# Will this change to a Trainium2 kernel pass its check?

The kernel runs 3 model parts in a row (aimv2, helium, llama1b) on the 8 cores of one Trainium2 chip. It is written with Tile and Bass and kept as a source tree under src/, which a build step joins into one file. The check builds it, runs it in the instruction-level simulator with the race detector on, and compares the outputs with a reference. The source before the change passes.

## The change

~~~diff
--- a/src/aimv2/close.py
+++ b/src/aimv2/close.py
@@ -1,6 +1,6 @@
 from concourse import mybir
 from src.aimv2 import config, output
-from src.common import consts, pe
+from src.common import consts, evac, pe
 ALU = mybir.AluOpType
 ACT = mybir.ActivationFunctionType
 def reduce(nc, A, L, R, h, p):
@@ -30,10 +30,11 @@
                                     start=True, stop=True)
         n[c] = bank, L.pe.up(last)
     for c, (bank, at) in n.items():
-        L.pe.hold(nc.vector, at)
-        at = L.dve.up(nc.vector.tensor_copy(out=A[f"a_rows{h}"][:, 0, c * 512:(c + 1) * 512], in_=A.f32(bank)[0:32, :]))
-        R.free(bank, L.dve)
-    L.dve.hold(nc.vector, at)
+        L.pe.hold(nc.vector if c else nc.scalar, at)
+        evac.copy(nc, L, "dve" if c else "act", A[f"a_rows{h}"][:, 0, c * 512:(c + 1) * 512], A.f32(bank)[0:32, :])
+        R.free(bank, L.dve if c else L.act)
+    L.act.hold(nc.vector, L.act.n)
+    L.dve.hold(nc.vector, L.dve.n)
     L.dve.up(nc.vector.tensor_copy(out=A[f"a_rows{h}"][:, 1, :], in_=A[f"a_rows{h}"][:, 0, :]))
-    L.dve.last(A[f"a_rows{h}"])
+    L.ends(A, act=f"a_rows{h}", dve=f"a_rows{h}")
 
--- a/src/aimv2/stages.py
+++ b/src/aimv2/stages.py
@@ -5,7 +5,6 @@
 from src.common import norms, pe
 from src.helium import angles, fold
 from src.helium import loads as h_loads
-from src.llama1b import cache
 from src.llama1b import loads as l_loads
 def attention(K):
     with K.section("aimv2_attention") as (nc, A, L, W, R):
@@ -31,8 +30,7 @@
             s = projection.project(nc, A, L, R, g, n)
             if g == 0:
                 L.pe.hold(nc.sync, A.ready["a_mixS", 0][1])
-                for name in ("q", "k"):
-                    h_loads.raw(nc, A, W, K.ins, name)
+                h_loads.raw(nc, A, W, K.ins, "q")
         pe.warm(nc, A, L, 2)
         n = projection.factor(nc, A, L, R, A["a_sq"], A["a_rs"][:, :], s, 1024, config.EPS)
         for h in range(2):
@@ -55,8 +53,6 @@
         hidden.down(nc, A, L, R, h, p, 0)
         if h == 0:
             fold.chunks(nc, A, L, W, "k", range(4 * p, 4 * p + 4))
-        else:
-            cache.pairs(nc, A, L, W, "K", p)
         L.ends(A, pe=f"a_wd a_hid{h}")
     send(K, h, p)
 def first_up(K):
@@ -65,8 +61,8 @@
             hidden.up(nc, A, L, R, h, m)
             if m == 1:
                 L.pe.hold(nc.sync, L.pe.n)
-                h_loads.raw(nc, A, W, K.ins, "v")
-                h_loads.output(nc, A, W, K.ins)
+                for name in ("k", "v"):
+                    h_loads.raw(nc, A, W, K.ins, name)
         L.ends(A, pe="a_wg a_wu a_hmT0 a_hmT1", act="a_sil0 a_sil1", dve="a_sil1 a_hid1")
 def second_up(K):
     with K.section("aimv2_up1") as (nc, A, L, W, R):
@@ -74,13 +70,17 @@
             hidden.up(nc, A, L, R, 1, m)
             if m == 1:
                 L.pe.hold(nc.sync, L.pe.n)
-                l_loads.cache(nc, A, W, K.ins, "K")
+                h_loads.output(nc, A, W, K.ins)
             fold.chunks(nc, A, L, W, "v", range(4 * m - 4, 4 * m))
         nc.scalar.preload_act_table_set(norms.TABLES)
         for p in range(2):
             s = closing.reduce(nc, A, L, R, 0, p)
         pe.warm(nc, A, L, 2)
         closing.norm(nc, A, L, R, 0, s)
+        L.dve.hold(nc.sync, L.dve.n)
+        l_loads.side(nc, A, W, K.ins, "v")
+        l_loads.side(nc, A, W, K.ins, "k")
+        l_loads.weights(nc, A, W, K.ins)
         L.ends(A, pe="a_wg a_wu a_hmT1 a_rp00 a_rp01 a_sq0 ones consts", act="a_sil1 a_y0 a_sq0 a_rs0 eps",
                dve="a_y0 a_rs0 a_x1")
     K.X.move(K.A["a_uT0"][:, :, :, :], K.A["a_u0"][:, :, :], repeat="R p k t -> S p R k t")
@@ -89,8 +89,7 @@
         for p in range(2):
             s = closing.reduce(nc, A, L, R, 1, p)
         L.pe.hold(nc.sync, L.pe.n)
-        l_loads.side(nc, A, W, K.ins, "v")
-        l_loads.side(nc, A, W, K.ins, "k")
+        l_loads.cache(nc, A, W, K.ins, "K")
         closing.norm(nc, A, L, R, 1, s)
         L.ends(A, pe="a_rp10 a_rp11 a_sq1 ones consts", act="a_y1 a_sq1 a_rs1 eps", dve="a_y1 a_rs1 a_x1")
     K.X.move(K.A["a_uT1"][:, :, :, :], K.A["a_u1"][:, :, :], repeat="R p k t -> S p R k t")
--- a/src/common/layout.py
+++ b/src/common/layout.py
@@ -1,14 +1,12 @@
 REGIONS = (
-    (("a_x", "a_hs", "a_hT", "a_wq", "a_wk", "a_wv", "a_qT", "a_kT", "a_v", "a_p", "a_pT", "a_mixT"),
-     ("a_yp00", "a_yp01", "a_yp10", "a_yp11", "a_sil0", "a_sil1", "a_hid0", "a_hid1", "l_K2", "l_V", "l_w")),
-    (("a_wo",),
-     ("l_KT", "l_wo")),
+    (("a_x", "a_hs", "a_hT", "a_wq", "a_wk", "a_wv", "a_qT", "a_kT", "a_v", "a_mixT"),
+     ("a_sil0", "a_sil1", "a_hid0", "a_hid1", "l_K2", "l_V", "l_w")),
+    (("a_p",), ("a_yp00", "a_yp01"), ("a_rows0",)),
+    (("a_pT",), ("a_yp10", "a_yp11"), ("a_rows1",)),
+    (("a_wo",), ("l_KT", "l_wo")),
     (("h_wq", "h_wk", "h_wv"),
      ("h_qb", "h_t2", "h_qr", "h_p0", "h_p1", "h_p2", "l_wk", "l_pT", "l_dg", "l_vx", "l_M", "l_kn", "l_a", "l_b")),
-    (("l_K",),
-     ("h_pT0", "h_pT1", "h_pT2", "l_p", "a_rows0")),
-    (("a_wg", "a_wu", "a_wd"),
-     ("l_V2", "l_yp", "l_qk", "l_v", "a_rows1"),
-     ("l_y2",)),
+    (("l_K",), ("h_pT1", "h_pT2", "l_p")),
+    (("a_wg", "a_wu", "a_wd"), ("l_V2", "l_yp", "l_qk", "l_v"), ("l_y2",)),
 )
 
--- a/src/helium/stages.py
+++ b/src/helium/stages.py
@@ -30,7 +30,7 @@
     with K.section("helium_scout") as (nc, A, L, W, R):
         projection.scout(nc, A, L, R)
         L.pe.hold(nc.sync, L.pe.n)
-        l_loads.weights(nc, A, W, K.ins)
+        l_loads.cache(nc, A, W, K.ins, "V")
     K.X.move(K.A["h_x3A"][:, :, :, :], K.A["h_x3"][:, :, :], repeat="R p n t -> S p R n t")
 def output(K, i):
     with K.section(f"helium_output{i}") as (nc, A, L, W, R):
--- a/src/llama1b/stages.py
+++ b/src/llama1b/stages.py
@@ -8,9 +8,13 @@
 def constants(K):
     with K.section("llama1b_constants") as (nc, A, L, W, R):
         cache.constants(nc, A, L)
-def keys(K, pairs):
+def pairs(K):
+    with K.section("llama1b_pairs") as (nc, A, L, W, R):
+        for c in range(2):
+            cache.pairs(nc, A, L, W, "K", c)
+def keys(K, which):
     with K.section("llama1b_keys") as (nc, A, L, W, R):
-        for a in pairs:
+        for a in which:
             cache.turn(nc, A, L, R, a, "dve" if a % 2 else "act", 0)
 def values(K):
     with K.section("llama1b_values") as (nc, A, L, W, R):
@@ -25,7 +29,6 @@
     with K.section("llama1b_gain") as (nc, A, L, W, R):
         projections.gain(nc, A, L)
         L.dve.hold(nc.sync, 1)
-        loads.cache(nc, A, W, K.ins, "V")
         loads.output(nc, A, W, K.ins)
 def project(K):
     with K.section("llama1b_project") as (nc, A, L, W, R):
--- a/src/schedule.py
+++ b/src/schedule.py
@@ -17,41 +17,44 @@
         aimv2.second_up(K)
         aimv2.down(K, 1, 0)
         aimv2.down(K, 1, 1)
+        aimv2.rows(K, 0)
         helium.project(K, 0)
         helium.turn(K, 0)
         aimv2.close(K)
         helium.weights(K, 0)
-        llama.keys(K, range(0, 4))
-        aimv2.rows(K, 0)
         helium.mix(K, 0)
         llama.merge(K)
-        llama.keys(K, range(4, 8))
+        llama.pairs(K)
         aimv2.rows(K, 1)
+        llama.keys(K, range(0, 4))
         helium.scout(K)
         helium.send(K, 0)
         helium.project(K, 1)
         llama.gain(K)
         helium.turn(K, 1)
+        llama.project(K)
         aimv2.result(K, 0)
         aimv2.result(K, 1)
-        llama.project(K)
+        llama.keys(K, range(4, 8))
         helium.weights(K, 1)
+        llama.weights(K)
         helium.weights(K, 2)
-        llama.weights(K)
         helium.mix(K, 1)
         llama.values(K)
         llama.mix(K)
         helium.mix(K, 2)
+        store(K, outs[0][:, :].rearrange("(i p) n -> p i n", p=128), K.A["a_y0A"][:, :, :])
         llama.output(K)
         for i in range(3):
             helium.output(K, i)
+            if i:
+                store_block(K, outs, i - 1)
         llama.total(K)
-        results(K, outs)
-def results(K, outs):
-    nc, A = K.nc, K.A
+        store_block(K, outs, 2)
+        store(K, outs[2][:, :], K.A["l_y2"][:, :])
+def store(K, out, src):
     with K.tc.If(K.pid == 0):
-        nc.sync.dma_start(out=outs[0][:, :].rearrange("(i p) n -> p i n", p=128), in_=A["a_y0A"][:, :, :])
-        for i in range(3):
-            nc.sync.dma_start(out=outs[1][i * 128:(i + 1) * 128, :], in_=A[f"h_y1A{i}"][:, :, :].rearrange("p r n -> p (r n)"))
-        nc.sync.dma_start(out=outs[2][:, :], in_=A["l_y2"][:, :])
+        K.nc.sync.dma_start(out=out, in_=src)
+def store_block(K, outs, i):
+    store(K, outs[1][i * 128:(i + 1) * 128, :], K.A[f"h_y1A{i}"][:, :, :].rearrange("p r n -> p (r n)"))
 
~~~

## Review

The change moves loads, evacuations, tile regions and stage order. This look lists the files of the source tree: which files hold the layout, the load helpers, the semaphore ladder and the stages that the change touches?

~~~text
$ wc -l src/*
    1 src/NAME
   38 src/aimv2/attend.py
   38 src/aimv2/close.py
   26 src/aimv2/config.py
   52 src/aimv2/front.py
   32 src/aimv2/loads.py
   43 src/aimv2/mlp.py
   35 src/aimv2/norm.py
   53 src/aimv2/output.py
   25 src/aimv2/qkv.py
  109 src/aimv2/stages.py
  206 src/build.py
   35 src/common/arena.py
   31 src/common/consts.py
    3 src/common/dtypes.py
    7 src/common/evac.py
   31 src/common/exchange.py
   30 src/common/kit.py
   34 src/common/lanes.py
   13 src/common/layout.py
   21 src/common/norms.py
   17 src/common/pe.py
   15 src/common/ring.py
   14 src/common/softmax.py
   23 src/common/stream.py
   16 src/helium/angles.py
   58 src/helium/attend.py
   17 src/helium/config.py
   21 src/helium/fold.py
   16 src/helium/loads.py
   24 src/helium/output.py
   29 src/helium/qkv.py
   25 src/helium/rope.py
   39 src/helium/stages.py
   33 src/llama1b/cache.py
   14 src/llama1b/config.py
   20 src/llama1b/loads.py
   32 src/llama1b/mix.py
   37 src/llama1b/output.py
   24 src/llama1b/project.py
   48 src/llama1b/rope.py
   36 src/llama1b/scores.py
   49 src/llama1b/stages.py
   14 src/main.py
   56 src/schedule.py
 1540 total
~~~

The list shows src/common/arena.py and src/common/layout.py for placement and src/common/lanes.py for counts. This look opens the arena: how are tiles placed in a region?

~~~text
$ cat -n src/common/arena.py | sed -n '1,35p'
1	from src.common import layout
2	from src.common.dtypes import BF, F32
3	BASE = 16512
4	def width(shape, dtype):
5	    n = 2 if dtype == BF else 4
6	    for s in shape[1:]:
7	        n *= s
8	    return (n + 31) // 32 * 32
9	class Arena:
10	    def __init__(self, nc):
11	        self.nc, self.end, self.t, self.ready = nc, BASE, {}, {}
12	        self.banks = [nc.alloc_psum_tensor(f"bank{i}", (128, 512), F32) for i in range(8)]
13	    def place(self, name, shape, dtype=BF):
14	        t = self.nc.alloc_sbuf_tensor_at(name, tuple(shape), dtype, offset=self.end)
15	        self.end += width(shape, dtype)
16	        self.t[name] = t
17	        return t
18	    def plan(self, *tables):
19	        todo = {name: (shape, dtype) for table in tables for name, shape, dtype in table}
20	        for generations in layout.REGIONS:
21	            start = top = self.end
22	            for names in generations:
23	                self.end = start
24	                for name in names:
25	                    self.place(name, *todo.pop(name))
26	                top = max(top, self.end)
27	            self.end = top
28	        for name, (shape, dtype) in todo.items():
29	            self.place(name, shape, dtype)
30	    def __getitem__(self, name):
31	        return self.t[name]
32	    def f32(self, b):
33	        return self.banks[b][:, :]
34	    def bf16(self, b):
35	        return self.banks[b][:, :].bitcast(BF)
~~~

The file list placed the counts in src/common/lanes.py. This look opens it: what do up, hold, last and ends do?

~~~text
$ cat -n src/common/lanes.py | sed -n '1,34p'
1	from contextlib import contextmanager
2	class Lane:
3	    def __init__(self, home, name):
4	        self.home, self.sem, self.n, self.seen = home, home.tc.alloc_semaphore(name), 0, {}
5	    def up(self, ins, by=1):
6	        ins.then_inc(self.sem, by)
7	        self.n += by
8	        return self.n
9	    def hold(self, engine, n):
10	        if n > self.seen.get(engine.engine, 0):
11	            engine.wait_ge(self.sem, n)
12	            self.seen[engine.engine] = n
13	    def last(self, *tensors):
14	        self.home.done.setdefault((self.sem, self.n), []).extend(t[:] for t in tensors)
15	class Lanes:
16	    def __init__(self, tc, loads):
17	        self.tc, self.done = tc, None
18	        self.pe, self.act, self.dve, self.pool = (Lane(self, n) for n in ("pe", "act", "dve", "pool"))
19	        self.loads = [Lane(self, f"load{i}") for i in range(loads)]
20	    def ends(self, A, **names):
21	        for lane, text in names.items():
22	            getattr(self, lane).last(*(A[name] for name in text.split()))
23	    @contextmanager
24	    def section(self, name):
25	        lanes = [self.pe, self.act, self.dve, self.pool, *self.loads]
26	        for lane in lanes:
27	            lane.n, lane.seen = 0, {}
28	        self.done = {}
29	        with self.tc.tile_critical(name=name, done=self.done):
30	            yield
31	            for lane in lanes:
32	                if lane.n:
33	                    self.done.setdefault((lane.sem, lane.n), [])
34	        self.done = None
~~~

Arena.plan places each group of a region from the same start, and lanes are zeroed per section. Hazards to close: region sharing, rows waits on two engines, cross-engine bank reuse. Which actions does close.py hold?

~~~text
$ cat -n src/aimv2/close.py | sed -n '1,38p'
1	from concourse import mybir
2	from src.aimv2 import config, output
3	from src.common import consts, pe
4	ALU = mybir.AluOpType
5	ACT = mybir.ActivationFunctionType
6	def reduce(nc, A, L, R, h, p):
7	    bank, ks, part = R.take(nc.tensor), slice(4 * p, 4 * p + 4), A[f"a_rp{h}{p}"]
8	    out = A.f32(bank)[:, 0:128].rearrange("p (k t) -> p k t", k=4)
9	    n = L.pe.up(pe.group(nc, out, ((consts.get(A, "ident"), part[:, r, :, :]) for r in range(8))))
10	    L.pe.hold(nc.vector, n)
11	    y = A[f"a_y{h}"][:, ks, :]
12	    n = L.dve.up(nc.vector.tensor_tensor(out=y, in0=out, in1=A["a_x1"][:, ks, 32 * h:32 * h + 32], op=ALU.add))
13	    R.free(bank, L.dve)
14	    L.dve.hold(nc.scalar, n)
15	    return L.act.up(nc.scalar.activation(out=A[f"a_sq{h}"][:, ks, :], in_=y, func=ACT.Square))
16	def norm(nc, A, L, R, h, at):
17	    n = output.factor(nc, A, L, R, A[f"a_sq{h}"], A[f"a_rs{h}"][:, :], at, 1024, config.NEXT_EPS)
18	    L.act.hold(nc.vector, n)
19	    L.dve.hold(nc.vector, L.dve.n)
20	    t, w = 16 - 16 * h, 16 + 16 * h
21	    L.dve.up(nc.vector.tensor_tensor(out=A[f"a_u{h}"][:, :, :], in0=A[f"a_y{h}"][:, :, t:t + w],
22	                                     in1=A[f"a_rs{h}"][:, t:t + w].unsqueeze(1).to_broadcast((128, 8, w)), op=ALU.mult))
23	    L.dve.last(A[f"a_u{h}"])
24	def rows(nc, A, L, R, h):
25	    n = {}
26	    for c in range(2):
27	        bank = R.take(nc.tensor)
28	        for k in range(8):
29	            last = nc.tensor.matmul(A.f32(bank)[0:32, k::8], A[f"a_y{h}"][:, k, :], consts.get(A, "ident")[:, c * 64:(c + 1) * 64],
30	                                    start=True, stop=True)
31	        n[c] = bank, L.pe.up(last)
32	    for c, (bank, at) in n.items():
33	        L.pe.hold(nc.vector, at)
34	        at = L.dve.up(nc.vector.tensor_copy(out=A[f"a_rows{h}"][:, 0, c * 512:(c + 1) * 512], in_=A.f32(bank)[0:32, :]))
35	        R.free(bank, L.dve)
36	    L.dve.hold(nc.vector, at)
37	    L.dve.up(nc.vector.tensor_copy(out=A[f"a_rows{h}"][:, 1, :], in_=A[f"a_rows{h}"][:, 0, :]))
38	    L.dve.last(A[f"a_rows{h}"])
~~~

The arena and lanes lines gave the placement and count rules. This look opens the AIMv2 stages: at which point in each section is each load issued, and which tiles do the sections declare as ended on which lane?

~~~text
$ cat -n src/aimv2/stages.py | sed -n '1,80p'
1	from src.aimv2 import close as closing
2	from src.aimv2 import config, front, loads
3	from src.aimv2 import mlp as hidden
4	from src.aimv2 import output as projection
5	from src.common import norms, pe
6	from src.helium import angles, fold
7	from src.helium import loads as h_loads
8	from src.llama1b import cache
9	from src.llama1b import loads as l_loads
10	def attention(K):
11	    with K.section("aimv2_attention") as (nc, A, L, W, R):
12	        nc.scalar.preload_act_table_set(norms.TABLES)
13	        loads.first(nc, A, W, K.ins, K.table)
14	        norms.constants(nc, A, L)
15	        loads.output(nc, A, W, K.ins, (0, 1))
16	        K.pid = nc.sync.partition_id()
17	        loads.second(nc, A, W, K.ins, K.pid)
18	        loads.output(nc, A, W, K.ins, (2, 3))
19	        loads.third(nc, A, W, K.ins, K.table)
20	        h_loads.small(nc, A, W, K.ins)
21	        l_loads.small(nc, A, W, K.ins)
22	        front.run(nc, A, L, W, R)
23	    K.X.move(K.A["a_mixS"][:, :, :], K.A["a_mixT"][:, :], rearrange="R e (S t) -> S e R t", sizes=dict(R=8, S=8, t=64))
24	def output(K):
25	    with K.section("helium_twice") as (nc, A, L, W, R):
26	        angles.twice(nc, A, L, W)
27	    K.warm(8)
28	    with K.section("aimv2_output") as (nc, A, L, W, R):
29	        n = projection.residual(nc, A, L, W, R)
30	        for g in range(2):
31	            s = projection.project(nc, A, L, R, g, n)
32	            if g == 0:
33	                L.pe.hold(nc.sync, A.ready["a_mixS", 0][1])
34	                for name in ("q", "k"):
35	                    h_loads.raw(nc, A, W, K.ins, name)
36	        pe.warm(nc, A, L, 2)
37	        n = projection.factor(nc, A, L, R, A["a_sq"], A["a_rs"][:, :], s, 1024, config.EPS)
38	        for h in range(2):
39	            projection.spread(nc, A, L, h, n)
40	        nc.scalar.preload_act_table_set("silu_and_others")
41	        L.ends(A, pe="a_wo a_mixS a_sq ones consts", act="a_xrT a_x1 a_sq a_rs eps", dve="a_xrT a_x1 a_xg a_g a_rs")
42	    for h in range(2):
43	        K.X.move(K.A[f"a_hmT{h}"][:, :, :, :], K.A[f"a_hm{h}"][:, :, :], repeat="R p k t -> S p R k t")
44	    with K.section("helium_fold_q") as (nc, A, L, W, R):
45	        fold.gains(nc, A, L, W)
46	        fold.chunks(nc, A, L, W, "q", range(8))
47	        L.ends(A, dve="h_g2 h_g")
48	        angles.turn(nc, A, L, R)
49	        pe.warm(nc, A, L, 16)
50	def send(K, h, p):
51	    K.X.move(K.A[f"a_rp{h}{p}"][:, :, :, :], K.A[f"a_yp{h}{p}"][:, :, :, :].rearrange("p s k t -> p (s k t)"),
52	             rearrange="R p (S k t) -> S p R k t", sizes=dict(R=8, S=8, k=4, t=32))
53	def down(K, h, p):
54	    with K.section(f"aimv2_down{h}{p}") as (nc, A, L, W, R):
55	        hidden.down(nc, A, L, R, h, p, 0)
56	        if h == 0:
57	            fold.chunks(nc, A, L, W, "k", range(4 * p, 4 * p + 4))
58	        else:
59	            cache.pairs(nc, A, L, W, "K", p)
60	        L.ends(A, pe=f"a_wd a_hid{h}")
61	    send(K, h, p)
62	def first_up(K):
63	    with K.section("aimv2_up0") as (nc, A, L, W, R):
64	        for h, m in ((0, 0), (0, 1), (0, 2), (1, 0)):
65	            hidden.up(nc, A, L, R, h, m)
66	            if m == 1:
67	                L.pe.hold(nc.sync, L.pe.n)
68	                h_loads.raw(nc, A, W, K.ins, "v")
69	                h_loads.output(nc, A, W, K.ins)
70	        L.ends(A, pe="a_wg a_wu a_hmT0 a_hmT1", act="a_sil0 a_sil1", dve="a_sil1 a_hid1")
71	def second_up(K):
72	    with K.section("aimv2_up1") as (nc, A, L, W, R):
73	        for m in (1, 2):
74	            hidden.up(nc, A, L, R, 1, m)
75	            if m == 1:
76	                L.pe.hold(nc.sync, L.pe.n)
77	                l_loads.cache(nc, A, W, K.ins, "K")
78	            fold.chunks(nc, A, L, W, "v", range(4 * m - 4, 4 * m))
79	        nc.scalar.preload_act_table_set(norms.TABLES)
80	        for p in range(2):
~~~

The file list names src/common/ring.py with 15 lines. This look opens the ring of PSUM banks: does R.free with a different lane than before still make the next taker of a bank wait for the right engine?

~~~text
$ cat -n src/common/ring.py | sed -n '1,15p'
1	class Ring:
2	    def __init__(self, A, banks):
3	        self.A, self.banks, self.at, self.credit = A, banks, 0, {}
4	    def open(self):
5	        self.credit = {}
6	    def take(self, engine):
7	        bank = self.banks[self.at % len(self.banks)]
8	        self.at += 1
9	        if bank in self.credit:
10	            lane, n = self.credit.pop(bank)
11	            lane.hold(engine, n)
12	        return bank
13	    def free(self, bank, lane):
14	        self.credit[bank] = (lane, lane.n)
15	        lane.last(self.A.banks[bank])
~~~

The change calls evac.copy, listed as src/common/evac.py with 7 lines. This look opens it: which arguments does it take, and which lane does it raise for act and for dve?

~~~text
$ cat -n src/common/evac.py | sed -n '1,7p'
1	from concourse import mybir
2	COPY = mybir.ActivationFunctionType.Copy
3	def copy(nc, L, on, out, in_, scale=1.0):
4	    if on == "act":
5	        return L.act.up(nc.scalar.activation(out=out, in_=in_, func=COPY, scale=scale))
6	    assert scale == 1.0
7	    return L.dve.up(nc.vector.tensor_copy(out=out, in_=in_))
~~~

Side loads l_wk now stand in section aimv2_up1 beside the fold of v, while layout.py puts l_wk over h_wq, h_wk or h_wv. The shapes of the Helium tiles stand in src/helium/config.py of the file list. This look opens it: what are the bytes per partition of h_wq, h_wk, h_wv, h_qb, h_t2, h_qr and h_p0 to h_p2?

~~~text
$ cat -n src/helium/config.py | sed -n '1,17p'
1	from src.common.dtypes import BF, F32
2	SCALE = 0.088388348
3	SCOUT = 16
4	TENSORS = [
5	    ("h_wq", (128, 2, 8, 256), BF), ("h_wk", (128, 2, 8, 128), BF), ("h_wv", (128, 2, 8, 128), BF), ("h_wo", (128, 16, 256), BF),
6	    ("h_g2", (128, 2, 8), BF), ("h_g", (128, 2, 2, 8), F32),
7	    ("h_fq", (128, 8, 256), BF), ("h_fk", (128, 8, 128), BF), ("h_fv", (128, 8, 128), BF),
8	    ("h_cs", (128, 2, 3, 64), BF), ("h_cs2", (128, 2, 3, 64, 2), BF), ("h_csT", (128, 2, 384), BF),
9	    ("h_qb", (128, 4, 384), BF), ("h_t2", (128, 3, 384), BF), ("h_qr", (128, 3, 384), BF),
10	    ("h_v", (128, 3, 128), BF), ("h_x20", (128, 1, 256), BF), ("h_x21", (128, 2, 256), BF),
11	    ("h_scout", (128, 2, 16), BF), ("h_scoutA", (128, 8, 2, 16), BF), ("h_x3", (128, 2, 16), BF), ("h_x3A", (128, 8, 2, 16), BF),
12	]
13	for _i in range(3):
14	    _n = 128 * (_i + 1)
15	    TENSORS += [(f"h_stat{_i}", (128, 3, 2), F32), (f"h_p{_i}", (128, 2, _n), BF), (f"h_pT{_i}", (128, _i + 1, 2, 128), BF),
16	                (f"h_mix{_i}", (128, 2, 128), BF), (f"h_mixA{_i}", (128, 8, 2, 128), BF),
17	                (f"h_y1{_i}", (128, 256), BF), (f"h_y1A{_i}", (128, 8, 256), BF)]
~~~

This look opens src/llama1b/config.py: what is the shape of l_wk?

~~~text
$ cat -n src/llama1b/config.py | sed -n '1,14p'
1	from src.common.dtypes import BF, F32
2	EPS = 1e-6
3	SCALE = 0.125
4	PITCH = 72
5	TENSORS = [
6	    ("l_w", (128, 16, 384), BF), ("l_wk", (128, 16, 64), BF), ("l_wv", (128, 16, 64), BF), ("l_wo", (128, 2, 2048), BF),
7	    ("l_g", (128, 16), BF), ("l_cs", (16, 2, 32), BF), ("l_cos", (16, 2, 32), F32), ("l_sin", (16, 2, 32), F32),
8	    ("l_K", (128, 16, 4, 64), BF), ("l_V", (128, 16, 4, 64), BF), ("l_K2", (128, 8, 4, 2, 64), BF), ("l_V2", (128, 8, 4, 2, 64), BF),
9	    ("l_KT", (128, 8, 512), BF), ("l_h", (128, 16, 16), BF), ("l_sq", (128, 16, 16), F32), ("l_s16", (128, 16), F32),
10	    ("l_ones", (128, 1), F32), ("l_rs", (16, 1), F32), ("l_a", (16, 5, 2, 32), F32), ("l_b", (16, 5, 2, 32), F32),
11	    ("l_qk", (16, 5, 64), BF), ("l_v", (16, 64), BF), ("l_Q", (128, 8 * PITCH), BF), ("l_kn", (128, 8), BF),
12	    ("l_vx", (64, 2, 64), BF), ("l_stat", (64, 8), F32), ("l_p", (64, 512), BF), ("l_pT", (128, 4, 64), BF),
13	    ("l_dg", (64, 64), BF), ("l_M", (128, 2, 16), BF), ("l_yp", (16, 2048), BF), ("l_rp", (128, 2048), BF), ("l_y2", (16, 2048), BF),
14	]
~~~

The AIMv2 stages call fold.chunks for q, k and v, and the file list names src/helium/fold.py. This look opens it: on which engine does the fold run, which tiles does it read, and does it write elsewhere than the raw weights?

~~~text
$ cat -n src/helium/fold.py | sed -n '1,21p'
1	from concourse import mybir
2	from src.helium import config
3	ALU = mybir.AluOpType
4	PAIRS = {"q": ("h_wq", "h_fq"), "k": ("h_wk", "h_fk"), "v": ("h_wv", "h_fv")}
5	def gains(nc, A, L, W):
6	    W.hold(nc.vector, "h_g2")
7	    for c, scale in enumerate((config.SCALE, 1.0)):
8	        n = L.dve.up(nc.vector.tensor_scalar(out=A["h_g"][:, c, :, :], in0=A["h_g2"][:, :, :], scalar1=scale, scalar2=None, op0=ALU.mult))
9	    L.dve.hold(nc.vector, n)
10	def chunks(nc, A, L, W, name, ks):
11	    raw, out = PAIRS[name]
12	    w, g, first = A[raw], A["h_g"][:, 0 if name == "q" else 1, :, :], {}
13	    W.hold(nc.vector, *((raw, c, b) for c in range(2) for b in range(2)))
14	    for k in ks:
15	        first[k] = L.dve.up(nc.vector.tensor_scalar(out=A[out][:, k, :], in0=w[:, 0, k, :], scalar1=g[:, 0, k:k + 1], scalar2=None,
16	                                                    op0=ALU.mult))
17	    for k in ks:
18	        L.dve.hold(nc.vector, first[k])
19	        f = A[out][:, k, :]
20	        L.dve.up(nc.vector.scalar_tensor_tensor(out=f, in0=w[:, 1, k, :], scalar=g[:, 1, k:k + 1], in1=f, op0=ALU.mult, op1=ALU.add))
21	    L.dve.last(A[raw], A[out], A["h_g"])
~~~

Fold reads h_wk and h_wv on DVE and both are counted, so the hold on L.dve.n before l_wk covers the fold of v. By the printed shapes h_pT0 leaves a shared region and adds 512 bytes. The helium config gives h_pT0 as a tile of its own size, and l_K now stays live until llama1b_pairs. This look opens src/helium/attend.py: do weights(0) or mix(0) write h_pT1, h_pT2 or other tiles on the bytes of l_K?

~~~text
$ cat -n src/helium/attend.py | sed -n '1,58p'
1	from concourse import mybir
2	from src.common import consts, evac, pe
3	ALU = mybir.AluOpType
4	ACT = mybir.ActivationFunctionType
5	X = mybir.AxisListType.X
6	def scores(nc, A, L, R, i, at):
7	    L.dve.hold(nc.tensor, at)
8	    n, tok, out = (i + 1) * 128, slice(i * 128, (i + 1) * 128), []
9	    for h in range(2):
10	        bank = R.take(nc.tensor)
11	        s = A.f32(bank)
12	        nc.tensor.matmul(s[:, 0:n], A["h_qr"][:, 1 + h, tok], A["h_qr"][:, 0, 0:n], start=True, stop=False)
13	        last = nc.tensor.matmul(s[:, tok], consts.get(A, "ident"), consts.get(A, "mask"), start=False, stop=True)
14	        out.append((bank, L.pe.up(last)))
15	    return out
16	def weights(nc, A, L, R, i, banks):
17	    n, st, e = (i + 1) * 128, A[f"h_stat{i}"], []
18	    for h, (bank, at) in enumerate(banks):
19	        s = A.f32(bank)[:, 0:n]
20	        L.pe.hold(nc.vector, at)
21	        m = L.dve.up(nc.vector.tensor_reduce(out=st[:, 0, h:h + 1], in_=s, axis=X, op=ALU.max, negate=True))
22	        L.dve.last(A.banks[bank])
23	        L.dve.hold(nc.scalar, m)
24	        e.append(L.act.up(nc.scalar.activation(out=A[f"h_p{i}"][:, h, :], in_=s, func=ACT.Exp, bias=st[:, 0, h:h + 1],
25	                                               accum_out=st[:, 1, h:h + 1])))
26	        R.free(bank, L.act)
27	    L.act.hold(nc.vector, e[1])
28	    r = L.dve.up(nc.vector.reciprocal(out=st[:, 2, :], in_=st[:, 1, :]))
29	    L.dve.hold(nc.vector, r)
30	    for h in range(2):
31	        p = A[f"h_p{i}"][:, h, :]
32	        n = L.dve.up(nc.vector.tensor_scalar(out=p, in0=p, scalar1=st[:, 2, h:h + 1], scalar2=None, op0=ALU.mult))
33	    return n
34	def turn(nc, A, L, R, i, at):
35	    L.dve.hold(nc.tensor, at)
36	    m, out = 2 * (i + 1), A[f"h_pT{i}"][:, :, :, :].rearrange("p j h t -> p (j h t)")
37	    for a in range(0, m, 4):
38	        blocks, bank = range(a, min(a + 4, m)), R.take(nc.tensor)
39	        n = L.pe.up(pe.turn(nc, [A.f32(bank)[:, (c - a) * 128:(c - a + 1) * 128] for c in blocks],
40	                            [A[f"h_p{i}"][:, c % 2, (c // 2) * 128:(c // 2) * 128 + 128] for c in blocks], consts.get(A, "ident")))
41	        on = "dve" if a else "act"
42	        L.pe.hold(nc.vector if a else nc.scalar, n)
43	        evac.copy(nc, L, on, out[:, a * 128:blocks[-1] * 128 + 128], A.f32(bank)[:, 0:len(blocks) * 128])
44	        R.free(bank, L.dve if a else L.act)
45	    return L.act.n, L.dve.n
46	def mix(nc, A, L, R, i, at, scout):
47	    L.act.hold(nc.tensor, at[0])
48	    L.dve.hold(nc.tensor, at[1])
49	    bank = R.take(nc.tensor)
50	    out = A.f32(bank)[:, 0:256].rearrange("p (h t) -> p h t", h=2)
51	    n = L.pe.up(pe.group(nc, out, ((A["h_v"][:, j, :], A[f"h_pT{i}"][:, j, :, :]) for j in range(i + 1))))
52	    L.pe.hold(nc.vector, n)
53	    if scout:
54	        L.dve.up(nc.vector.tensor_copy(out=A["h_scout"][:, :, :], in_=out[:, :, 1:32:2]))
55	        L.dve.last(A["h_scout"])
56	    L.dve.up(nc.vector.tensor_copy(out=A[f"h_mix{i}"][:, :, :], in_=out))
57	    R.free(bank, L.dve)
58	    L.dve.last(A[f"h_mix{i}"])
~~~

attend.py writes h_pT{i} only in the turn of that i. a_rows0 and a_rows1 now lie on a_yp tiles sent by remote moves, and the order of a_rows0 behind the send of a_yp stays open. This look opens src/helium/stages.py: which tickets and tiles do project, turn, scout and output use around the moved sections?

~~~text
$ cat -n src/helium/stages.py | sed -n '1,39p'
1	from src.helium import attend as attention
2	from src.helium import output as projection
3	from src.helium import qkv, rope
4	from src.llama1b import loads as l_loads
5	def project(K, p):
6	    with K.section(f"helium_qkv{p}") as (nc, A, L, W, R):
7	        for first in (0, 2):
8	            qkv.pair(nc, A, L, R, p, first, "dve" if first else "act")
9	        L.ends(A, pe=f"a_uT{p} h_fq h_fk h_fv", act="h_qb", dve="h_qb")
10	def turn(K, p):
11	    with K.section(f"helium_rope{p}") as (nc, A, L, W, R):
12	        rope.turn(nc, A, L, R, p, (0, 0))
13	        qkv.values(nc, A, L, R, p, 0)
14	        L.ends(A, pe="h_qb consts", act="h_v", dve="h_qb h_t2 h_qr h_csT")
15	def weights(K, i):
16	    with K.section(f"helium_weights{i}") as (nc, A, L, W, R):
17	        attention.weights(nc, A, L, R, i, attention.scores(nc, A, L, R, i, 0))
18	        L.ends(A, pe="h_qr consts", act=f"h_p{i} h_stat{i}", dve=f"h_p{i} h_stat{i}")
19	def mix(K, i):
20	    with K.section(f"helium_mix{i}") as (nc, A, L, W, R):
21	        attention.mix(nc, A, L, R, i, attention.turn(nc, A, L, R, i, 0), i == 0)
22	        L.ends(A, pe=f"h_p{i} h_v h_pT{i} consts", act=f"h_pT{i}", dve=f"h_pT{i}")
23	    if i == 0:
24	        K.X.move(K.A["h_scoutA"][:, :, :, :], K.A["h_scout"][:, :, :], repeat="R p h t -> S p R h t")
25	    else:
26	        send(K, i)
27	def send(K, i):
28	    K.X.move(K.A[f"h_mixA{i}"][:, :, :, :], K.A[f"h_mix{i}"][:, :, :], repeat="R p h t -> S p R h t")
29	def scout(K):
30	    with K.section("helium_scout") as (nc, A, L, W, R):
31	        projection.scout(nc, A, L, R)
32	        L.pe.hold(nc.sync, L.pe.n)
33	        l_loads.weights(nc, A, W, K.ins)
34	    K.X.move(K.A["h_x3A"][:, :, :, :], K.A["h_x3"][:, :, :], repeat="R p n t -> S p R n t")
35	def output(K, i):
36	    with K.section(f"helium_output{i}") as (nc, A, L, W, R):
37	        projection.block(nc, A, L, R, i)
38	    y1 = K.A[f"h_y1A{i}"]
39	    K.X.to_first(y1[:, :, :], lambda r: [(y1[:, r, :], K.A[f"h_y1{i}"][:, :])])
~~~

src/helium/stages.py waits on no load tickets itself; its project, turn, weights and mix list ends there, scout and output do not; project lists h_fq, h_fk and h_fv, not the raw weights. Still open are the source of the a_yp moves and the If arms between sections. Which outcome does the check of the changed kernel give?

## Verdict

1. The change moves loads, pairs, rows and stores, regroups regions and puts half of each rows copy on ACT.
2. l_wk (2048 bytes) lies at 10752 of its region, over h_wk (8192 to 12288) and h_wv (from 12288). fold.py lines 15 to 20 read these on DVE; the changed aimv2_up1 holds sync on L.dve.n before the load. This is closed; project lists h_fq, h_fk and h_fv, not the raw weights.
3. l_K lives until llama1b_pairs. h_pT0 now lies outside and adds 512 bytes; attend.py lines 35 to 43 write h_pT{i} in mix i, and mixes 1 and 2 follow pairs.
4. Rows: each copy out of a bank waits for its PE count, the final DVE copy waits for ACT and DVE, ends lists both lanes, and ring.py lines 13 to 15 credit each bank to its copying engine. This is closed.
5. a_rows0 and a_rows1 now overwrite sources of a_yp moves. Move-source completion was not read. This weighs most and is open. Mid-schedule If stores are open too.
6. The outcome is likely a pass.

Forecast: passes.

## The check

~~~text
tile_stack_aimv2_helium_llama1b.py: 43 modules, 1382 lines
Relative error of output 0 in the simulator: 3.955e-03
Relative error of output 1 in the simulator: 6.541e-03
Relative error of output 2 in the simulator: 7.869e-03
1 passed
~~~

## What the pass rests on

The check passed, so rows, stores, size and the a_yp moves caused no failure in that run; the reason for it is not shown. Inside aimv2_up1 the new l_wk load shares 512 bytes with h_wv, which the fold reads. Does the kernel fail when the sync queue's hold on L.dve.n before the side loads is gone?

In aimv2_up1 the hold of sync on L.dve.n keeps the DMA into l_wk behind the fold of h_wv. l_wk covers region bytes 10752 to 12800 and h_wv starts at 12288, so they share 512 bytes, which are half 0, k 0 and 1 of h_wv. The DVE reads them in fold.chunks after the first hidden.up. Tile adds no waits between the instructions of one section's body (docs, 02-tile.md, Critical sections), and the other explicit hold of sync there is on the PE count taken before that fold. Without the hold nothing read orders the DMA write behind the DVE read.

~~~diff
--- a/src/aimv2/stages.py
+++ b/src/aimv2/stages.py
@@ -77,7 +77,6 @@
             s = closing.reduce(nc, A, L, R, 0, p)
         pe.warm(nc, A, L, 2)
         closing.norm(nc, A, L, R, 0, s)
-        L.dve.hold(nc.sync, L.dve.n)
         l_loads.side(nc, A, W, K.ins, "v")
         l_loads.side(nc, A, W, K.ins, "k")
         l_loads.weights(nc, A, W, K.ins)
~~~

The likely result is a data race: RaceCondition between the sync DMA that writes l_wk, src/common/stream.py line 15, and a DVE read of h_wv in the fold, src/helium/fold.py line 15, in section aimv2_up1.

~~~text
tile_stack_aimv2_helium_llama1b.py: 43 modules, 1381 lines
E   concourse.bass_interp.WorkerRaceCondition: Worker process crashed during simulation: 1 (exit code 1), 2 (exit code 1), 3 (exit code 1), 4 (exit code 1), 5 (exit code 1), 6 (exit code 1), 7 (exit code 1), 8 (exit code 1)
E   Worker 1 raised bass_rust.RaceCondition: Single-core race (core 0)
E   WRITE(timed_kernel/l_wk_131) without proper synchronization with prior op READ(timed_kernel/h_wv_124) which is DVE instruction #77, but this WRITE is only synchronized with DVE instructions through #75. The current op is SDMA packets on HWDGE queue of SP (qSPDynamicHW) engines 0,1,2,3,4,5,6,7,8,9,10,11,12,13,14,15 (#45 on engine 0).
E   Prior Instruction I-1105 : DVE TensorScalarPtr wait:S[load5]>=64 out=[dt.bfloat16@timed_kernel/h_fv_190_set:[[1024, 128], [1, 128]]] in=[dt.bfloat16@timed_kernel/h_wv_124_set:[[2048, 128], [1, 128]], dt.float32@timed_kernel/h_g_187_set+16:[[32, 128], [1, 1]]] op0=AluOpType.mult reverse0=False op1=AluOpType.bypass reverse1=False apply_transpose=False is_tensor_scalar_addr=False is_scalar_tensor_tensor=False is_tensor_tensor_scan=False negate_second_output=False  update:S[dve]++1 layer=timed_kernel
E   Current Instruction I-1194 :  SP DMACopy wait:S[dve]>=75 out=[dt.bfloat16@timed_kernel/l_wk_131_set:[[1024, 128], [128, 8], [1, 128]]] in=[dt.bfloat16@llama1b_w_k_set:[[128, 128], [16384, 8], [1, 128]]] queue=qSPDynamicHW mode=Copy oob_is_err=True cce_op=AluOpType.bypass single_packet=False ant_dge_precooked=True  update:S[load0]+=16 layer=timed_kernel
E   Prior READ AP: PhysicalAccessPattern(ap=[[2048, 128], [1, 128]], offset=0, dtype=dt.bfloat16, dynamic_ap_info=None, memref='timed_kernel/h_wv_124', memsetref='timed_kernel/h_wv_124_set', shape_register=None, bass_ap=None)
E   Current WRITE AP: PhysicalAccessPattern(ap=[[1024, 128], [128, 8], [1, 128]], offset=0, dtype=dt.bfloat16, dynamic_ap_info=None, memref='timed_kernel/l_wk_131', memsetref='timed_kernel/l_wk_131_set', shape_register=None, bass_ap=None)
E   Shadow view of prior READ:637
E   Shadow view of current WRITE:664
E   Prior Instruction Traceback:
E     File "test_sim_stack_aimv2_helium_llama1b.py", line 1161, in test_tile_stack_aimv2_helium_llama1b
E       _rtest()
E     File "test_sim_stack_aimv2_helium_llama1b.py", line 867, in test_tile_stack_aimv2_helium_llama1b
E       _ret = tile_stack_aimv2_helium_llama1b_kernel(tc, ins, outs)
E     File "src/main.py:14, in tile_stack_aimv2_helium_llama1b_kernel
E       schedule__run(tc, ins, outs)
E     File "src/schedule.py:17, in schedule__run
E       aimv2_stages__second_up(K)
E     File "src/aimv2/stages.py:74, in aimv2_stages__second_up
E       helium_fold__chunks(nc, A, L, W, "v", range(4 * m - 4, 4 * m))
E     File "src/helium/fold.py:15, in helium_fold__chunks
E       first[k] = L.dve.up(nc.vector.tensor_scalar(out=A[out][:, k, :], in0=w[:, 0, k, :], scalar1=g[:, 0, k:k + 1], scalar2=None,
E   Current Instruction Traceback:
E     File "test_sim_stack_aimv2_helium_llama1b.py", line 1161, in test_tile_stack_aimv2_helium_llama1b
E       _rtest()
E     File "test_sim_stack_aimv2_helium_llama1b.py", line 867, in test_tile_stack_aimv2_helium_llama1b
E       _ret = tile_stack_aimv2_helium_llama1b_kernel(tc, ins, outs)
E     File "src/main.py:14, in tile_stack_aimv2_helium_llama1b_kernel
E       schedule__run(tc, ins, outs)
E     File "src/schedule.py:17, in schedule__run
E       aimv2_stages__second_up(K)
E     File "src/aimv2/stages.py:81, in aimv2_stages__second_up
E       llama1b_loads__side(nc, A, W, K.ins, "k")
E     File "src/llama1b/loads.py:14, in llama1b_loads__side
E       W.load("l_w" + which, ins["llama1b_w_" + which][:, :].rearrange("(r q n) m -> q r (n m)", r=8, n=2),
E     File "src/common/stream.py:15, in load
E       lane.up(engine.dma_start(out=dst, in_=src), 16)
E   caused by RuntimeError: in instruction I-1194: OpDebugInfo(OpDebugInfoData { op_name: None, tensorizer_id: None, filename: Some("tile_stack_aimv2_helium_llama1b.py"), lineno: Some(803), bass_funcname: Some("common_stream__Stream.load"), kernel_name: Some("test_tile_stack_aimv2_helium_llama1b:timed_kernel"), 
E   (The other workers' errors are in this exception's `raised`, and on stderr.)
1 failed
~~~

## Why

In `src/aimv2/stages.py` the change loads `l_wk` in section `aimv2_up1`, where `fold.chunks` also reads `h_wv` on DVE. By the layout and shapes, the two tiles share 512 bytes per partition. The line `L.dve.hold(nc.sync, L.dve.n)` makes the sync queue wait on semaphore `dve` before the side loads. With it the check passed; with it alone removed, the race detector raised RaceCondition: the `l_wk` write still waited for `dve` 75, but the `h_wv` read was DVE instruction #77. The runs do not isolate the reuse of the `a_yp` bytes by `a_rows0` and `a_rows1`, the two-engine rows copies or the moved stores.

The `l_wk` load passed in a section after the last fold of `h_wv`, and in the fold's own section behind the DVE hold, but raced there without it.

Read before the verdict: src/common/arena.py:1-35, src/common/lanes.py:1-34, src/aimv2/close.py:1-38, src/aimv2/stages.py:1-80, src/common/ring.py:1-15, src/common/evac.py:1-7, src/helium/config.py:1-17, src/llama1b/config.py:1-14, src/helium/fold.py:1-21, src/helium/attend.py:1-58, src/helium/stages.py:1-39.
